# Will this change to a Trainium2 kernel pass its check?

The kernel runs 3 model parts in a row (glmedge, zamba, falcon3) on the 8 cores of one Trainium2 chip. It is written with Tile and Bass and kept as a source tree under src/, which a build step joins into one file. The check builds it, runs it in the instruction-level simulator with the race detector on, and compares the outputs with a reference. The source before the change passes.

## The change

~~~diff
--- a/src/glmedge/order.py
+++ b/src/glmedge/order.py
@@ -7,7 +7,9 @@
     for b in range(2):
         prep.transpose(k, b, 4)
         prep.statistics(k, b)
+    clock.keep(k, 14, 3)
     qkv.project(k, 0, qkv.K)
+    clock.keep(k, 12, 3)
     prep.transpose(k, 2)
     prep.statistics(k, 2)
     qkv.project(k, 0, qkv.V)
@@ -44,14 +46,14 @@
     attention.transpose(k, 1)
     clock.keep(k, 8, 5)
     attention.mix(k, 1)
+    oproj.project(k, 0)
+    oproj.residual(k, 0)
     attention.scores(k, 2)
+    oproj.hand_over(k, 0)
     attention.exponents(k, 2)
     attention.divide(k, 2)
-    clock.keep(k, 16, 5)
-    oproj.project(k, 0)
-    oproj.residual(k, 0)
+    clock.keep(k, 24, 3)
     attention.transpose(k, 2)
-    oproj.hand_over(k, 0)
     attention.mix(k, 2)
     oproj.project(k, 1)
     oproj.residual(k, 1)
~~~

## Review

The change adds two clock.keep calls, replaces a third and moves oproj calls in src/glmedge/order.py. This read is to show the order file up to line 80: which calls stand around the moved lines, and in what sequence?

~~~text
$ cat -n src/glmedge/order.py | sed -n '1,80p'
1	from src.common import clock, norm, vectors
2	from src.glmedge import attention, down, ffn, oproj, prep, qkv
3	from src.zamba import prep as zprep
4	FRONT, REAR = (0, 1), (2, 3)
5	def emit(k):
6	    clock.keep(k, 42, 3)
7	    for b in range(2):
8	        prep.transpose(k, b, 4)
9	        prep.statistics(k, b)
10	    qkv.project(k, 0, qkv.K)
11	    prep.transpose(k, 2)
12	    prep.statistics(k, 2)
13	    qkv.project(k, 0, qkv.V)
14	    qkv.project(k, 1, qkv.K)
15	    prep.double(k)
16	    prep.turn_tables(k)
17	    norm.spread(k, 0, 5, 6, 3)
18	    prep.scale_tables(k)
19	    vectors.own(k)
20	    qkv.project(k, 0, qkv.Q0)
21	    qkv.project(k, 0, qkv.Q1)
22	    qkv.values(k, 0)
23	    qkv.project(k, 1, qkv.V)
24	    qkv.rotate(k, 0)
25	    qkv.project(k, 1, qkv.Q0)
26	    attention.scores(k, 0)
27	    attention.exponents(k, 0)
28	    attention.divide(k, 0)
29	    qkv.project(k, 1, qkv.Q1)
30	    qkv.project(k, 2, qkv.K)
31	    attention.transpose(k, 0)
32	    qkv.values(k, 1)
33	    qkv.project(k, 2, qkv.V)
34	    attention.mix(k, 0)
35	    qkv.rotate(k, 1)
36	    qkv.project(k, 2, qkv.Q0)
37	    prep.own(k)
38	    attention.scores(k, 1)
39	    qkv.project(k, 2, qkv.Q1)
40	    attention.exponents(k, 1)
41	    qkv.values(k, 2)
42	    attention.divide(k, 1)
43	    qkv.rotate(k, 2)
44	    attention.transpose(k, 1)
45	    clock.keep(k, 8, 5)
46	    attention.mix(k, 1)
47	    attention.scores(k, 2)
48	    attention.exponents(k, 2)
49	    attention.divide(k, 2)
50	    clock.keep(k, 16, 5)
51	    oproj.project(k, 0)
52	    oproj.residual(k, 0)
53	    attention.transpose(k, 2)
54	    oproj.hand_over(k, 0)
55	    attention.mix(k, 2)
56	    oproj.project(k, 1)
57	    oproj.residual(k, 1)
58	    oproj.hand_over(k, 1)
59	    ffn.statistics(k, 0)
60	    for half in range(2):
61	        ffn.project(k, 0, half, (0,))
62	    oproj.project(k, 2)
63	    oproj.residual(k, 2)
64	    ffn.project(k, 0, 0, (1,))
65	    oproj.hand_over(k, 2)
66	    oproj.tell(k)
67	    ffn.project(k, 0, 1, (1,))
68	    ffn.spread(k, 0)
69	    ffn.activate(k, 0)
70	    feed(k, 1)
71	    feed(k, 2)
72	    for span in ((0,), (1,)):
73	        for half in range(2):
74	            ffn.project(k, 3, half, span)
75	    ffn.activate(k, 3)
76	    feed(k, 4)
77	    down.project(k, 0, FRONT + REAR)
78	    feed(k, 5)
79	    zprep.emit(k)
80	    down.project(k, 1, FRONT + REAR)
~~~

With the change, oproj.project 0 and residual 0 now stand before attention.scores 2, and hand_over 0 before exponents 2. This listing is to show the source files: which ones define clock, oproj and attention?

~~~text
$ wc -l src/*
    1 src/NAME
  206 src/build.py
   34 src/common/arena.py
    6 src/common/clock.py
   39 src/common/consts.py
   34 src/common/exchange.py
    9 src/common/kernel.py
    5 src/common/matmul.py
   36 src/common/norm.py
   35 src/common/outputs.py
   27 src/common/partial.py
   27 src/common/sems.py
   12 src/common/softmax.py
   25 src/common/stream.py
    5 src/common/types.py
   41 src/common/vectors.py
   52 src/falcon3/attend.py
    5 src/falcon3/config.py
   26 src/falcon3/final.py
   24 src/falcon3/keys.py
   28 src/falcon3/loads.py
   17 src/falcon3/oproj.py
   14 src/falcon3/plan.py
   45 src/falcon3/qkv.py
   34 src/falcon3/tokens.py
   53 src/glmedge/attention.py
    3 src/glmedge/config.py
   55 src/glmedge/down.py
   57 src/glmedge/ffn.py
   22 src/glmedge/loads.py
   44 src/glmedge/oproj.py
   93 src/glmedge/order.py
   15 src/glmedge/plan.py
   69 src/glmedge/prep.py
   48 src/glmedge/qkv.py
   16 src/main.py
  162 src/schedule.py
    3 src/zamba/config.py
   26 src/zamba/conv.py
   58 src/zamba/dt.py
   42 src/zamba/gate.py
   22 src/zamba/link.py
   23 src/zamba/loads.py
   40 src/zamba/oproj.py
   19 src/zamba/plan.py
   26 src/zamba/prep.py
   74 src/zamba/project.py
   48 src/zamba/scan.py
 1805 total
~~~

The order file gave the sequence around the moved lines. This read is to show the helper behind clock.keep: which engine, memory and operands does it use, and what do its two numbers mean?

~~~text
$ cat -n src/common/clock.py | sed -n '1,60p'
1	def keep(k, n, bank):
2	    k.pe.wait_ge(k.s.const_dve, 1)
3	    if bank == 5:
4	        k.pe.wait_ge(k.s.own_act, 3)
5	    for _ in range(n):
6	        k.pe.matmul(k.bank[bank][:, 0:128], k.t.ones[:], k.t.ones[:], start=True, stop=True)
~~~

This read is to show the output projection: which PSUM banks, SBUF tiles and semaphores do project, residual, hand_over and tell use?

~~~text
$ cat -n src/glmedge/oproj.py | sed -n '1,80p'
1	from src.common import exchange, matmul, norm, stream, vectors
2	from src.common.types import AF, OP
3	from src.glmedge import plan
4	def bank(k, b):
5	    return k.bank[3 - b % 2]
6	def _squares(k, b):
7	    return k.t.sq[:, b % 2]
8	def project(k, b):
9	    s, w = k.s, stream.view(k, plan.WO, 16, 256)
10	    if b == 0:
11	        k.pe.wait_ge(s.full[plan.WO], 32)
12	    k.pe.wait_ge(s.v_act, (2, 3, 3)[b])
13	    if b == 2:
14	        k.pe.wait_ge(s.oproj_dve, 3)
15	    k.pe.wait_ge(s.recv[exchange.MIX][b], 16)
16	    heads = exchange.place(k, exchange.MIX, b)
17	    for m in range(2):
18	        pairs = [(w[:, c, m * 128:(m + 1) * 128], heads[:, c // 2, c % 2 * 128:c % 2 * 128 + 128]) for c in range(16)]
19	        last = matmul.run(k, bank(k, b)[:, m * 128:(m + 1) * 128], pairs)
20	    last.then_inc(s.oproj_pe, 1)
21	def residual(k, b):
22	    t, s, cols, ps = k.t, k.s, slice(b * 128, (b + 1) * 128), bank(k, b)
23	    k.dve.wait_ge(s.own_pool, 2)
24	    k.dve.wait_ge(s.oproj_pe, b + 1)
25	    k.dve.tensor_tensor(out=t.x1[:, :, cols], in0=ps[:, 0:256].rearrange("p (m t) -> p m t", m=2), in1=t.xT[:, :, cols], op=OP.add).then_inc(s.oproj_dve, 1)
26	    for m in range(2):
27	        k.dve.scalar_tensor_tensor(out=t.m_x1[:, b, m * 128:(m + 1) * 128], in0=ps[:, m * 128:(m + 1) * 128], scalar=t.vec[:, vectors.GM + m:vectors.GM + m + 1],
28	                                   in1=t.xTg[:, m, cols], op0=OP.mult, op1=OP.add).then_inc(s.oproj_dve, 1)
29	    k.act.wait_ge(s.oproj_dve, 3 * b + 1)
30	    if b == 2:
31	        k.act.wait_ge(s.ss_pe, 1)
32	    k.act.activation(_squares(k, b), t.x1[:, :, cols], AF.Square).then_inc(s.oproj_act, 1)
33	def hand_over(k, b):
34	    s, ps = k.s, k.bank[5][:, 480 + b:481 + b]
35	    if b == 0:
36	        k.pe.wait_ge(s.own_act, 3)
37	    k.pe.wait_ge(s.oproj_act, b + 1)
38	    norm.partial(k, _squares(k, b), ps)
39	    norm.attach(k, b + 1, ps, k.t.m_x1[:, b, 256:])
40	    k.pool.wait_ge(s.ss_dve, b + 1)
41	    exchange.send(k, exchange.X1, b, k.t.m_x1[:, b, :], s.sent)
42	def tell(k):
43	    k.pool.wait_ge(k.s.oproj_pe, 3)
44	    exchange.tell(k, 0, exchange.MIX)
~~~

This read is to show the attention stage: which PSUM banks and SBUF tiles do scores, exponents, divide, transpose and mix take, and on which engines?

~~~text
$ cat -n src/glmedge/attention.py | sed -n '1,80p'
1	from src.common import consts, exchange, softmax
2	from src.common.types import BF16
3	from src.glmedge import config
4	def scores(k, b):
5	    t, s, n = k.t, k.s, (b + 1) * 128
6	    if b == 0:
7	        k.pe.wait_ge(s.const_pool, consts.MASKS)
8	        k.pe.wait_ge(s.prep_dve, 12)
9	    k.pe.wait_ge(s.qkv_dve, 3 * b + 3)
10	    for h in range(2):
11	        ps, u = k.bank[6 + h], 2 * b + h
12	        if b > 0:
13	            k.pe.wait_ge(s.att_act, u - 1)
14	        k.pe.matmul(ps[:, :n], t.rot[:, 1 + h, b * 128:(b + 1) * 128], t.rot[:, 0, :n], start=True, stop=False)
15	        k.pe.matmul(ps[:, n - 128:n], t.ident[:], t.mask[:], start=False, stop=True).then_inc(s.att_pe, 1)
16	def exponents(k, b):
17	    t, s, n, two = k.t, k.s, (b + 1) * 128, slice(2 * b, 2 * b + 2)
18	    k.dve.wait_ge(s.att_pe, 2 * b + 2)
19	    softmax.shift(k, k.psum[:, 6:8, 0:n], [t.stat[:, i, two] for i in range(4)], config.SCALE, s.att_max, 2 * b)
20	    k.act.wait_ge(s.att_max, 2 * b + 2)
21	    for u in (2 * b, 2 * b + 1):
22	        softmax.exponent(k, t.p[:, u, :n], k.bank[6 + u % 2][:, :n], t.stat[:, 1, u:u + 1], t.stat[:, 2, u:u + 1], config.SCALE).then_inc(s.att_act, 1)
23	def divide(k, b):
24	    t, s, n, two = k.t, k.s, (b + 1) * 128, slice(2 * b, 2 * b + 2)
25	    k.dve.wait_ge(s.att_act, 2 * b + 2)
26	    rows = [(t.p[:, u, :n], t.stat[:, 3, u:u + 1]) for u in (2 * b, 2 * b + 1)]
27	    softmax.divide(k, rows, [t.stat[:, i, two] for i in range(4)], s.att_dve, 3 * b)
28	def transpose(k, b):
29	    t, s, half = k.t, k.s, k.bank[0][:].bitcast(BF16)
30	    k.pe.wait_ge(s.prep_dve, 12)
31	    k.pe.wait_ge(s.att_pt, b)
32	    for h in range(2):
33	        k.pe.wait_ge(s.att_dve, 3 * b + h + 2)
34	        for r in range(b + 1):
35	            last = k.pe.transpose(half[:, h * 384 + r * 128:h * 384 + (r + 1) * 128], t.p[:, 2 * b + h, r * 128:(r + 1) * 128], t.ident[:])
36	    last.then_inc(s.att_tp, 1)
37	    k.act.wait_ge(s.att_tp, b + 1)
38	    k.act.copy(t.pT[:, :, 0:b + 1, b * 128:(b + 1) * 128], half[:, 0:768].rearrange("p (h r t) -> p h r t", h=2, r=3)[:, :, 0:b + 1, :]).then_inc(s.att_pt, 1)
39	def mix(k, b):
40	    t, s, ps = k.t, k.s, k.bank[1]
41	    k.pe.wait_ge(s.v_act, b + 1)
42	    k.pe.wait_ge(s.att_mix, b)
43	    k.pe.wait_ge(s.att_pt, b + 1)
44	    for h in range(2):
45	        for r in range(b + 1):
46	            last = k.pe.matmul(ps[:, h * 128:(h + 1) * 128], t.v[:, r, :], t.pT[:, h, r, b * 128:(b + 1) * 128], start=r == 0, stop=r == b)
47	    last.then_inc(s.att_pv, 1)
48	    k.act.wait_ge(s.att_pv, b + 1)
49	    k.act.copy(t.m_mix[:, b, :], ps[:, 0:256]).then_inc(s.att_mix, 1)
50	    k.pool.wait_ge(s.att_mix, b + 1)
51	    if b == 0:
52	        k.pool.wait_ge(s.entered, 16)
53	    exchange.send(k, exchange.MIX, b, t.m_mix[:, b, :], s.sent)
~~~

attention.scores waits on qkv_dve at 3*b+3 and oproj.project 0 waits on v_act 2 and writes bank 3, so moving it before scores 2 could lose a qkv_dve 9 wait. This read is to show qkv: which banks do project, rotate and values use, and which counts release them?

~~~text
$ cat -n src/glmedge/qkv.py | sed -n '1,48p'
1	from src.common import consts, matmul, stream
2	from src.common.types import AF, OP
3	from src.glmedge import plan
4	K, Q0, Q1, V = range(4)
5	def project(k, b, i):
6	    t, s, ps = k.t, k.s, k.bank[2 + b % 2]
7	    kv, q = stream.view(k, plan.WKV, 2, 16, 128), stream.view(k, plan.WQ, 16, 256)
8	    x, out = t.xg[:, :, b * 128:(b + 1) * 128], ps[:, i * 128:(i + 1) * 128]
9	    if i == K:
10	        if b == 0:
11	            k.pe.wait_ge(s.full[plan.WKV], 32)
12	        elif b == 2:
13	            k.pe.wait_ge(s.v_act, 1)
14	        k.pe.wait_ge(s.prep_dve, 4 * b + 4)
15	    elif (i, b) == (Q0, 0):
16	        k.pe.wait_ge(s.full[plan.WQ], 32)
17	    if i == V:
18	        matmul.run(k, out, [(x[:, c, :], kv[:, 1, c, :]) for c in range(16)])
19	        return
20	    w = kv[:, 0] if i == K else q[:, :, i * 128 - 128:i * 128]
21	    last = matmul.run(k, out, [(w[:, c, :], x[:, c, :]) for c in range(16)])
22	    if i < Q1:
23	        return
24	    last.then_inc(s.qkv_pe, 1)
25	    k.act.wait_ge(s.qkv_pe, b + 1)
26	    if b == 2:
27	        k.act.wait_ge(s.qkv_dve, 3)
28	    k.act.copy(t.raw[:, b % 2], ps[:, 0:384].rearrange("p (i t) -> p i t", i=3)).then_inc(s.qkv_act, 1)
29	def rotate(k, b):
30	    t, s, ps = k.t, k.s, k.bank[4]
31	    three, cols = [128, 3, 128], slice(b * 128, (b + 1) * 128)
32	    table = lambda i: t.tables[:, i, cols].unsqueeze(1).to_broadcast(three)
33	    k.pe.wait_ge(s.const_dve, consts.PERM)
34	    k.pe.wait_ge(s.tab_act, 1)
35	    k.pe.wait_ge(s.qkv_act, b + 1)
36	    k.pe.wait_ge(s.qkv_dve, 3 * b)
37	    k.pe.matmul(ps[:, 0:384], t.perm[:], t.raw[:, b % 2].rearrange("p i t -> p (i t)"), start=True, stop=True).then_inc(s.perm_pe, 1)
38	    k.dve.wait_ge(s.qkv_act, b + 1)
39	    k.dve.wait_ge(s.tab_dve, 4)
40	    k.dve.wait_ge(s.qkv_dve, 3 * b)
41	    k.dve.tensor_tensor(out=t.ra[:], in0=t.raw[:, b % 2], in1=table(0), op=OP.mult).then_inc(s.qkv_dve, 1)
42	    k.dve.wait_ge(s.perm_pe, b + 1)
43	    k.dve.tensor_tensor(out=t.rb[:], in0=ps[:, 0:384].rearrange("p (i t) -> p i t", i=3), in1=table(1), op=OP.mult).then_inc(s.qkv_dve, 1)
44	    k.dve.wait_ge(s.qkv_dve, 3 * b + 2)
45	    k.dve.tensor_tensor(out=t.rot[:, :, cols], in0=t.ra[:], in1=t.rb[:], op=OP.add).then_inc(s.qkv_dve, 1)
46	def values(k, b):
47	    k.act.wait_ge(k.s.norm_act, 2 * b + 2)
48	    k.act.activation(k.t.v[:, b, :], k.bank[2 + b % 2][:, 384:512], AF.Copy, scale=k.t.rs[:, b:b + 1]).then_inc(k.s.v_act, 1)
~~~

clock.keep writes columns 0 to 127 of its bank, and residual reads bank 3 in three DVE steps with oproj_act released after the first. This read is to show norm.partial and norm.attach: on what does the PE wait there, and does it cover the later two reads?

~~~text
$ cat -n src/common/norm.py | sed -n '1,36p'
1	from src.common.types import AF, F32
2	TABLE = "natural_log_exp_and_others"
3	PLAN = [
4	    ("ss", "state", 13824, [128, 12], F32), ("rs", "state", 13888, [128, 12], F32), ("eight", "state", 13952, [128, 8], F32),
5	    ("bc", "state", 9216, [128, 6, 128], F32),
6	]
7	def eps_tile(k, eps):
8	    return {1e-6: k.t.eps6, 1e-5: k.t.eps5}[eps]
9	def gathered(k, n, parts, width, eps):
10	    k.act.wait_ge(k.s.norm_act, 3 * n - 3)
11	    k.act.activation(k.t.eight[:], parts, AF.Copy, accum_out=k.t.ss[:, n:n + 1]).then_inc(k.s.norm_act, 1)
12	    root(k, slice(n, n + 1), width, eps, 3 * n - 2)
13	def root(k, cols, width, eps, before):
14	    t, s = k.t, k.s
15	    k.act.wait_ge(s.norm_act, before)
16	    k.act.activation(t.rs[:, cols], t.ss[:, cols], AF.Ln, bias=eps_tile(k, eps)[:], scale=1.0 / width).then_inc(s.norm_act, 1)
17	    k.act.wait_ge(s.norm_act, before + 1)
18	    k.act.activation(t.rs[:, cols], t.rs[:, cols], AF.Exp, scale=-0.5).then_inc(s.norm_act, 1)
19	def spread(k, n, bank, ready, count=1, first=0):
20	    t, s, ps = k.t, k.s, k.bank[bank][:, first:first + 128 * count]
21	    k.pe.wait_ge(s.norm_act, ready)
22	    k.pe.wait_ge(s.bc_act, n)
23	    for i in range(count):
24	        last = k.pe.matmul(ps[:, i * 128:(i + 1) * 128], t.rs[:, n + i:n + i + 1].to_broadcast([128, 128]), t.identf[:], start=True, stop=True)
25	    last.then_inc(s.norm_pe, count)
26	    k.act.wait_ge(s.norm_pe, n + count)
27	    k.act.copy(t.bc[:, n % 6:n % 6 + count, :], ps.rearrange("p (i t) -> p i t", i=count)).then_inc(s.bc_act, count)
28	def partial(k, squares, out, last=True):
29	    blocks = squares.shape[1]
30	    for m in range(blocks):
31	        ins = k.pe.matmul(out, squares[:, m, :], k.t.ones[:, 0:1], start=m == 0, stop=m == blocks - 1)
32	    if last:
33	        ins.then_inc(k.s.ss_pe, 1)
34	def attach(k, count, ps, message):
35	    k.dve.wait_ge(k.s.ss_pe, count)
36	    k.dve.tensor_copy(message.bitcast(F32), ps).then_inc(k.s.ss_dve, 1)
~~~

norm.attach showed DVE waits on ss_pe and an increment of ss_dve, with no PE wait. clock.keep waits on const_dve 1, and residual increments oproj_dve three times per block. This grep is to show the complete list of lines that name oproj_dve, oproj_act or clock.keep: does any PE wait on oproj_dve 3 stand before the new keep 24?

~~~text
$ grep -rnE 'oproj_dve|oproj_act|oproj_pe|clock\.keep' src
src/common/sems.py:8:    oproj_pe oproj_dve oproj_act ss_pe ss_dve
src/zamba/loads.py:13:    return [(plan.PG, (k.s.oproj_pe, 3), [(to[:, :, 64 * i:64 * i + 64], u[:, :, bass.ds(group * 64 + c, 64)]) for i, c in enumerate((4096, 4352))])]
src/glmedge/order.py:6:    clock.keep(k, 42, 3)
src/glmedge/order.py:45:    clock.keep(k, 8, 5)
src/glmedge/order.py:50:    clock.keep(k, 16, 5)
src/glmedge/ffn.py:24:            k.pe.wait_ge(s.oproj_dve, 9)
src/glmedge/prep.py:31:        clock.keep(k, fill, 3)
src/glmedge/oproj.py:14:        k.pe.wait_ge(s.oproj_dve, 3)
src/glmedge/oproj.py:20:    last.then_inc(s.oproj_pe, 1)
src/glmedge/oproj.py:24:    k.dve.wait_ge(s.oproj_pe, b + 1)
src/glmedge/oproj.py:25:    k.dve.tensor_tensor(out=t.x1[:, :, cols], in0=ps[:, 0:256].rearrange("p (m t) -> p m t", m=2), in1=t.xT[:, :, cols], op=OP.add).then_inc(s.oproj_dve, 1)
src/glmedge/oproj.py:28:                                   in1=t.xTg[:, m, cols], op0=OP.mult, op1=OP.add).then_inc(s.oproj_dve, 1)
src/glmedge/oproj.py:29:    k.act.wait_ge(s.oproj_dve, 3 * b + 1)
src/glmedge/oproj.py:32:    k.act.activation(_squares(k, b), t.x1[:, :, cols], AF.Square).then_inc(s.oproj_act, 1)
src/glmedge/oproj.py:37:    k.pe.wait_ge(s.oproj_act, b + 1)
src/glmedge/oproj.py:43:    k.pool.wait_ge(k.s.oproj_pe, 3)
~~~

The grep shows the PE waits on oproj_dve stand at oproj.py 14 for block 2 and ffn.py 24, both after the new keep 24. The listing named src/schedule.py. This read is to show its later part: how are instructions emitted?

~~~text
$ cat -n src/schedule.py | sed -n '80,159p'
80	    for g in range(2):
81	        scan.fade(k, 0, g, 0)
82	    for r in range(3):
83	        link.values(k, r)
84	    project.gate_silu(k, 0)
85	    for part in range(2):
86	        project.gate(k, 2, part)
87	    scan.mix(k, 0, 0)
88	    scan.mix(k, 0, 1)
89	    project.gate_scale(k, 2)
90	    gate.emit(k, 0)
91	    for r in range(2):
92	        scan.fade(k, 1, 0, r)
93	        turn(r)
94	    zoproj.project(k, 0, FRONT)
95	    gate.sums(k, 0)
96	    zoproj.project(k, 0, REAR)
97	    for b in range(3):
98	        outputs.arrived(k, 0, b)
99	    for r in range(2):
100	        scan.fade(k, 1, 1, r)
101	        turn(2 + r)
102	    project.gate_silu(k, 1)
103	    project.gate_silu(k, 2)
104	    k.act.preload_act_table_set(norm.TABLE)
105	    scan.mix(k, 1, 0)
106	    scan.mix(k, 1, 1)
107	    gate.emit(k, 1)
108	    turn(4, 5, 6, 7, 8, 9, 10, 11)
109	    zoproj.add(k, 0)
110	    tokens.emit(k)
111	    zoproj.project(k, 1, FRONT)
112	    for r in range(3):
113	        scan.fade(k, 2, 0, r)
114	        turn(12 + r)
115	    turn(15)
116	    gate.sums(k, 1)
117	    zoproj.project(k, 1, REAR)
118	    fqkv.statistics(k)
119	    fqkv.project(k)
120	    fqkv.rotate(k)
121	    zoproj.store(k, 0)
122	    scan.mix(k, 2, 0)
123	    scan.fade(k, 2, 1, 0)
124	    attend.scores(k)
125	    attend.weigh(k)
126	    for r in (1, 2):
127	        scan.fade(k, 2, 1, r)
128	    scan.mix(k, 2, 1)
129	    gate.emit(k, 2)
130	    attend.turn(k)
131	    attend.mix(k)
132	    zoproj.project(k, 2, FRONT)
133	    gate.sums(k, 2)
134	    outputs.arrived(k, 1, 0)
135	    zoproj.project(k, 2, REAR)
136	    foproj.project(k)
137	    zoproj.add(k, 1)
138	    zoproj.store(k, 1)
139	    zoproj.add(k, 2)
140	    zoproj.store(k, 2)
141	    outputs.arrived(k, 1, 1)
142	    final.emit(k)
143	def run(tc, ins, outs):
144	    k = Kernel(tc, ins, outs)
145	    k.stage = outputs.staging(k)
146	    done = {}
147	    with tc.tile_critical(name="stack", done=done):
148	        start(k)
149	        glmedge.emit(k)
150	        zamba_front(k)
151	        zamba_back(k)
152	        finish(k)
153	        done.update(outputs.done(k))
154	    outputs.store(k)
155	def finish(k):
156	    s = k.s
157	    outputs.arrived(k, 1, 2)
158	    k.pool.wait_ge(s.y_sent, 96)
159	    k.pool.wait_ge(s.told, 48)
~~~

clock.py shows clock.keep waits on const_dve and, for bank 5, own_act. This grep over lib/concourse is to show whether the race detector is a module of its own.

~~~text
$ grep -rnE 'race_detect|RaceDetect|detect_race|happens.before|vector_clock' lib/concourse
(library or docs, not printed)
~~~

The lib grep pointed to lib/concourse/race_detector.pyi, lines 2 to 241. This read is to show the detector's rule: is a PSUM write against an unordered read a report?

~~~text
$ cat -n lib/concourse/race_detector.pyi | sed -n '1,80p'
(library or docs, not printed)
~~~

schedule.py line 147 wraps start, glmedge.emit, zamba_front, zamba_back and finish in tc.tile_critical. This grep over docs/ is to show how a critical section treats its instructions: are they left without added waits?

~~~text
$ grep -rnE 'tile_critical|[Rr]ace (detector|condition)|race_detector' docs/trainium-docs/programming-models
(library or docs, not printed)
~~~

The detector stub describes PsumBankConflict for unordered accesses of two engines to the same PSUM bank and the same 32-partition quadrant, and 02-tile.md line 118 says that Tile puts no waits between the instructions of a critical section's body. Does the changed kernel report the unordered bank 3 access?

## Verdict

1. The change adds keep 14 and 12 on bank 3 early, moves oproj.project 0 and residual 0 before attention.scores 2, and replaces keep 16 on bank 5 by keep 24 on bank 3 after hand_over 0.
2. Early keeps: qkv.project 0 uses bank 2 (qkv.py 6); block 1 writes bank 3 later on the same PE. Closed.
3. project 0 before scores 2: it waits v_act 2 (oproj.py 12). The Act copy for block 1 stands before values 1, so the bank 3 readers are finished. Closed.
4. Queues: project 0 needs MIX 0, sent in mix 0, which stands earlier; scores 2 needs rotate 2, also earlier. The Pool sends keep their order. No cycle found.
5. Heaviest: residual 0 reads bank 3 in three DVE steps (oproj.py 25 to 28). Square waits only oproj_dve 1, hand_over has the PE wait oproj_act 1, and attach waits on DVE. keep waits const_dve 1. So the two m_x1 reads, counts 2 and 3, are not ordered before the PE writes. Before, keep wrote bank 5, and project 2 waits oproj_dve 3 (line 14). By 02-tile.md, Tile puts no waits between the instructions of a critical section's body, and the detector stub has PsumBankConflict for unordered accesses of two engines to the same bank and 32-partition quadrant. It fires.

Forecast: data race.

## The check

~~~text
tile_stack_glmedge_zamba_falcon3.py: 46 modules, 1648 lines
E   concourse.bass_interp.WorkerRaceCondition: Worker process crashed during simulation: 1 (exit code 1), 2 (exit code 1), 3 (exit code 1), 4 (exit code 1), 5 (exit code 1), 6 (exit code 1), 7 (exit code 1), 8 (exit code 1)
E   Worker 1 raised bass_rust.PsumBankConflict: PSUM bank conflict (core 0): PE WRITE(psum) and the earlier DVE READ(psum) both use PSUM bank 3, partitions 0-31, and nothing orders them: the earlier instruction is DVE instruction #49 and engine PE is only synchronized with DVE instructions through #48. Two engines may not access one 2048-byte PSUM bank within the same 32-partition quadrant at the same time, reads included and whether or not their bytes overlap (here partitions 0-127 on DVE and 0-127 on PE): the bank is one single-ported RAM per partition and the hardware does not arbitrate. On trn2 the NEFF runs to completion and NRT reports TRAINIUM_NC_ERROR_TYPE_PSUM_COLLISION (NRT_EXEC_COMPLETED_WITH_ERR, code 1004), a colliding read can return corrupted data and a colliding Activation or DVE write is mostly dropped; measured for every pairing of a PE write, an Activation read or write and a DVE read or write in one block, clean across quadrants and across banks. Order the two with a semaphore wait, or put them on different banks. (neuron-cc's scheduler fences such pairs, in a pas
E   Prior Instruction I-988 : DVE TensorScalarPtr out=[dt.bfloat16@timed_kernel/m_x1_124_set:[[774, 128], [1, 128]]] in=[dt.float32@psum_set+1536:[[4096, 128], [1, 128]], dt.float32@timed_kernel/vec_106_set:[[32, 128], [1, 1]], dt.float32@timed_kernel/xTg_133_set:[[768, 128], [1, 128]]] op0=AluOpType.mult reverse0=False op1=AluOpType.add reverse1=False apply_transpose=False is_tensor_scalar_addr=False is_scalar_tensor_tensor=True is_tensor_tensor_scan=False negate_second_output=False  update:S[oproj_dve]++1 layer=timed_kernel
E   Current Instruction I-1020 :  PE Matmult wait:S[const_dve]>=1 out=[dt.float32@psum_set+1536:[[4096, 128], [1, 128]]] in=[dt.bfloat16@timed_kernel/ones_98_set:[[128, 128], [1, 128]], dt.bfloat16@timed_kernel/ones_98_set:[[128, 128], [1, 128]]] start_tensor_calc=True stop_tensor_calc=True tile_size=(128, 128) tile_position=(0, 0)  layer=timed_kernel
E   Prior READ AP: PhysicalAccessPattern(ap=[[4096, 128], [1, 128]], offset=1536, dtype=dt.float32, dynamic_ap_info=None, memref='psum', memsetref='psum_set', shape_register=None, bass_ap=None)
E   Current WRITE AP: PhysicalAccessPattern(ap=[[4096, 128], [1, 128]], offset=1536, dtype=dt.float32, dynamic_ap_info=None, memref='psum', memsetref='psum_set', shape_register=None, bass_ap=None)
E   Prior Instruction Traceback:
E     File "test_sim_stack_glmedge_zamba_falcon3.py", line 1161, in test_tile_stack_glmedge_zamba_falcon3
E       _rtest()
E     File "test_sim_stack_glmedge_zamba_falcon3.py", line 867, in test_tile_stack_glmedge_zamba_falcon3
E       _ret = tile_stack_glmedge_zamba_falcon3_kernel(tc, ins, outs)
E     File "src/main.py:16, in tile_stack_glmedge_zamba_falcon3_kernel
E       schedule__run(tc, ins, outs)
E     File "src/schedule.py:149, in schedule__run
E       glmedge_order__emit(k)
E     File "src/glmedge/order.py:50, in glmedge_order__emit
E       glmedge_oproj__residual(k, 0)
E     File "src/glmedge/oproj.py:27, in glmedge_oproj__residual
E       k.dve.scalar_tensor_tensor(out=t.m_x1[:, b, m * 128:(m + 1) * 128], in0=ps[:, m * 128:(m + 1) * 128], scalar=t.vec[:, common_vectors__GM + m:common_vectors__GM + m + 1],
E   Current Instruction Traceback:
E     File "test_sim_stack_glmedge_zamba_falcon3.py", line 1161, in test_tile_stack_glmedge_zamba_falcon3
E       _rtest()
E     File "test_sim_stack_glmedge_zamba_falcon3.py", line 867, in test_tile_stack_glmedge_zamba_falcon3
E       _ret = tile_stack_glmedge_zamba_falcon3_kernel(tc, ins, outs)
E     File "src/main.py:16, in tile_stack_glmedge_zamba_falcon3_kernel
E       schedule__run(tc, ins, outs)
E     File "src/schedule.py:149, in schedule__run
E       glmedge_order__emit(k)
E     File "src/glmedge/order.py:55, in glmedge_order__emit
E       common_clock__keep(k, 24, 3)
E     File "src/common/clock.py:6, in common_clock__keep
E       k.pe.matmul(k.bank[bank][:, 0:128], k.t.ones[:], k.t.ones[:], start=True, stop=True)
E   (The other workers' errors are in this exception's `raised`, and on stderr.)
1 failed
~~~

## Finding the cause

The output showed the forecast conflict: DVE instruction #49, the first m_x1 step of oproj.residual 0, against keep 24 on bank 3. This grep in check.log is to show the messages of the workers: which ones are printed, and which bank, instruction numbers and pair do they name?

~~~text
$ grep -rnE 'PSUM bank conflict|RaceCondition|SemaphoreRace|only synchronized' check.log
445:E   concourse.bass_interp.WorkerRaceCondition: Worker process crashed during simulation: 1 (exit code 1), 2 (exit code 1), 3 (exit code 1), 4 (exit code 1), 5 (exit code 1), 6 (exit code 1), 7 (exit code 1), 8 (exit code 1)
446:E   Worker 1 raised bass_rust.PsumBankConflict: PSUM bank conflict (core 0): PE WRITE(psum) and the earlier DVE READ(psum) both use PSUM bank 3, partitions 0-31, and nothing orders them: the earlier instruction is DVE instruction #49 and engine PE is only synchronized with DVE instructions through #48. Two engines
~~~

The output showed that the PE is synchronized with DVE only through #48, the step before. This read is to show src/glmedge/order.py as changed: on which line does the new keep 24 stand?

~~~text
$ cat -n src/glmedge/order.py | sed -n '40,70p'
40	    attention.scores(k, 1)
41	    qkv.project(k, 2, qkv.Q1)
42	    attention.exponents(k, 1)
43	    qkv.values(k, 2)
44	    attention.divide(k, 1)
45	    qkv.rotate(k, 2)
46	    attention.transpose(k, 1)
47	    clock.keep(k, 8, 5)
48	    attention.mix(k, 1)
49	    oproj.project(k, 0)
50	    oproj.residual(k, 0)
51	    attention.scores(k, 2)
52	    oproj.hand_over(k, 0)
53	    attention.exponents(k, 2)
54	    attention.divide(k, 2)
55	    clock.keep(k, 24, 3)
56	    attention.transpose(k, 2)
57	    attention.mix(k, 2)
58	    oproj.project(k, 1)
59	    oproj.residual(k, 1)
60	    oproj.hand_over(k, 1)
61	    ffn.statistics(k, 0)
62	    for half in range(2):
63	        ffn.project(k, 0, half, (0,))
64	    oproj.project(k, 2)
65	    oproj.residual(k, 2)
66	    ffn.project(k, 0, 0, (1,))
67	    oproj.hand_over(k, 2)
68	    oproj.tell(k)
69	    ffn.project(k, 0, 1, (1,))
70	    ffn.spread(k, 0)
~~~

The log prints the message of worker 1 alone, that of core 0, and lists workers 1 to 8 as crashed. The message names DVE #49 against a PE write on bank 3, with PE ordered only through #48; order.py line 55 holds the keep once. Does a PE wait on oproj_dve 3 before that keep let the check pass?

The check reports PsumBankConflict on bank 3: the PE matmul of clock.keep (order.py 55, clock.py 6) against the DVE read of the first m_x1 step of oproj.residual 0 (oproj.py 27). residual 0 increments oproj_dve three times: x1, then m_x1 for m 0 and m 1. Square on Act waits for count 1, and hand_over 0 has the PE wait for oproj_act 1, so the PE is ordered after the x1 step, DVE #48, but not after #49 and the step after it. keep itself waits for const_dve 1. The line of the change that sets it off is clock.keep(k, 24, 3), placed after project 0 has filled bank 3; the old keep there used bank 5.

~~~diff
--- a/src/glmedge/order.py
+++ b/src/glmedge/order.py
@@ -52,6 +52,7 @@
     oproj.hand_over(k, 0)
     attention.exponents(k, 2)
     attention.divide(k, 2)
+    k.pe.wait_ge(k.s.oproj_dve, 3)
     clock.keep(k, 24, 3)
     attention.transpose(k, 2)
     attention.mix(k, 2)
~~~

The check likely passes: the three increments of residual 0 come first on oproj_dve, its DVE steps wait on nothing that stands after the keep, and bank 3 has no other reader between oproj.project 0 and oproj.project 2.

~~~text
tile_stack_glmedge_zamba_falcon3.py: 46 modules, 1649 lines
Relative error of output 0 in the simulator: 4.443e-03
Relative error of output 1 in the simulator: 6.791e-03
Relative error of output 2 in the simulator: 7.877e-03
1 passed
~~~

## Why

In src/glmedge/oproj.py, residual 0 reads PSUM bank 3 in three DVE steps, each incrementing oproj_dve: x1, then m_x1 twice. Square on Act waits for count 1, and hand_over 0 has the PE wait for Square through oproj_act, so the PE is ordered after the first step. The changed order.py then lets clock.keep(k, 24, 3) write bank 3. The check reported PsumBankConflict between keep's matmul and the first m_x1 read, DVE #49, with the PE synchronized only through #48. Adding a PE wait for oproj_dve 3 before that keep, and nothing else, made the check pass; the runs do not test the change's other edits separately.

A PE write to bank 3 ordered after only the first of residual 0's three reads failed, while writes behind a wait for oproj_dve 3, such as oproj.project 2, held.

Read before the verdict: src/glmedge/order.py:1-80, src/common/clock.py:1-60, src/glmedge/oproj.py:1-80, src/glmedge/attention.py:1-80, src/glmedge/qkv.py:1-48, src/common/norm.py:1-36, src/schedule.py:80-159, lib/concourse/race_detector.pyi:1-80.
